# Will this change to a Trainium2 kernel pass its check?

The kernel runs 3 model parts in a row (qwen306, citri, f5) on the 8 cores of one Trainium2 chip. It is written with Tile and Bass and kept as a source tree under src/, which a build step joins into one file. The check builds it, runs it in the instruction-level simulator with the race detector on, and compares the outputs with a reference. The source before the change passes.

## The change

~~~diff
--- a/src/citri/config.py
+++ b/src/citri/config.py
@@ -8,6 +8,6 @@
 POSITIONS = 640
 EPS = 1e-6
 AHEAD = (3, 7)
-WARM = {"pool": (2, 4), "gate": (0, 6)}
+WARM = {"pool": (0, 2), "gate": (0, 6)}
 EDGE = 52
 
--- a/src/citri/gate.py
+++ b/src/citri/gate.py
@@ -27,15 +27,11 @@
         for i in range(CT):
             m = self.k.nc.tensor.matmul(self.acc, t["g16"][:, i : i + 1].to_broadcast([128, 128]), t[f"cy{i // 3}"][:, i % 3, :], start=False, stop=i == CT - 1)
         s.ends_at(s.pe(m), self.k.arena.psum[0], *(t[x] for x in ("cx0", "cx1", "cy0", "cy1", "g16", "dg1")), self.k.consts.ones)
-def gate(k, b, fill, during=None, behind=None):
+def gate(k, b, fill, behind=None):
     nc, t, c, ar = k.nc, k.t, k.consts, k.arena
     n = COLS[b]
     with Section(k, f"citri_gate{b}") as s:
-        if b:
-            during(s)
-            x, yb, rest = t["x1"][:, :, 2 : 2 + n], t["yb"][:, :, 0:n], t["cen"][:, :, 0:n]
-            ready = s.dve(nc.vector.tensor_tensor(out=rest, in0=yb, in1=x, op=ALU.add))
-        else:
+        if b == 0:
             last_column(k, s, 1)
             ahead = Ahead(k, s)
             s.sp.need(ahead.conv(0))
@@ -49,7 +45,10 @@
         z = ar.bank(4)[0:96, 16:17]
         s.dve.need(s.pe(chain(s, z, [(cols(w.t, i, 96), t["pool16"][:, i : i + 1]) for i in range(CT)])))
         m = s.dve(nc.vector.tensor_scalar(out=t["z16"][0:96, :], in0=z, scalar1=c.col(f"b_sq{b}")[0:96, :], scalar2=0.0, op0=ALU.add, op1=ALU.max))
-        if b == 0:
+        if b:
+            x, yb, rest = t["x1"][:, :, 2 : 2 + n], t["yb"][:, :, 0:n], t["cen"][:, :, 0:n]
+            ready = s.dve(nc.vector.tensor_tensor(out=rest, in0=yb, in1=x, op=ALU.add))
+        else:
             ahead.conv(1)
         s.pe.need(m)
         gate, at = ar.bank(4)[:, 24:30], c.where[f"b_ex{b}"][1]
--- a/src/f5/attention.py
+++ b/src/f5/attention.py
@@ -3,7 +3,7 @@
 from src.common.norm import rstd_diagonal, spread
 from src.common.order import Section
 from src.common.warm import warm
-from src.f5.setup import scale_weights
+from src.f5.setup import prepare, scale_weights
 from src.f5.config import EPS, KT, QT, SCALE, WARM, source
 ALU, ACT = mybir.AluOpType, mybir.ActivationFunctionType
 def centre(k):
@@ -14,17 +14,18 @@
 def norm(k, rows, fill):
     nc, f, ar = k.nc, k.f, k.arena
     with Section(k, "f5_norm") as s:
-        k.late.project(s, "up", 2, 4)
+        biases = prepare(k, s)
         sq = s.act(nc.scalar.activation(f["sq"][:, 0:6, :], f["hS"][:], ACT.Square))
         rest = rstd_diagonal(k, s, [f["sq"][:, i % 6, :] for i in range(KT)], [sq] * KT, 64, 1.0, EPS, 7, f["rs"], f["dg"])
         next(rest)
-        k.late.product(s, 2, 4)
-        take = rows(s)
+        biases()
+        k.late.project(s, "up", 2, 4)
         wide, m = spread(k, s, f["dg"], 64, 7, next(rest))
         s.act.need(m)
         m = s.act(nc.scalar.copy(f["rsS"][:], wide))
         s.ends_at(m, f["rsS"], f["sq"], ar.psum[3], f["hS"])
-        take()
+        k.late.product(s, 2, 4)
+        rows(s)()
         nc.scalar.preload_act_table(ACT.Exp)
         marks = [s.dve(nc.vector.tensor_scalar(out=f["xb"][:, i, :], in0=k.t["y1T"][:, source(i), 0:64], scalar1=f["mb"][:, i : i + 1], scalar2=None, op0=ALU.add)) for i in range(KT)]
         s.ends_at(marks[-1], f["xb"], f["mb"], k.t["y1T"])
--- a/src/f5/setup.py
+++ b/src/f5/setup.py
@@ -67,11 +67,14 @@
     for j in range(3):
         m = chain(s, acc[:, j : j + 1], [(cols(w[:, kk, :], j), f["sh16"][:, kk : kk + 1]) for kk in range(KT)])
     shifted = s.pe(m)
-    s.dve.need(derived(k, s), shifted)
-    for j, (n, scale) in enumerate((("q", 1.0), ("k", SCALE), ("v", 1.0))):
-        m = s.dve(nc.vector.tensor_scalar(out=f["bias"][:, j : j + 1], in0=acc[:, j : j + 1], scalar1=c.col(f"f5_b_{n}"), scalar2=scale, op0=ALU.add, op1=ALU.mult))
-    s.ends_at(m, f["bias"], k.arena.psum[1], c.cols[2])
+    derived(k, s)
     s.ends_at(shifted, f["sh16"], item.t)
+    def biases():
+        s.dve.need(shifted)
+        for j, (n, scale) in enumerate((("q", 1.0), ("k", SCALE), ("v", 1.0))):
+            m = s.dve(nc.vector.tensor_scalar(out=f["bias"][:, j : j + 1], in0=acc[:, j : j + 1], scalar1=c.col(f"f5_b_{n}"), scalar2=scale, op0=ALU.add, op1=ALU.mult))
+        s.ends_at(m, f["bias"], k.arena.psum[1], c.cols[2])
+    return biases
 def scale_weights(k, s):
     nc, f, m = k.nc, k.f, None
     item = k.stream.use(s, "fqkv")[0]
--- a/src/schedule.py
+++ b/src/schedule.py
@@ -70,7 +70,7 @@
         block(k, 1)
         k.stream.fill("fwo1")
         sums(k, x)
-        gate(k, 1, None, lambda s: setup.prepare(k, s), lambda s, i, ready: setup.mean(k, s, i, ready))
+        gate(k, 1, None, lambda s, i, ready: setup.mean(k, s, i, ready))
         f5_attention.centre(k)
         x.gather_each(entry[0], sem=1)
         f5_attention.norm(k, lambda s: citri_output.own_rows(k, s), "fup3")
~~~

## Review

The diff moves setup.prepare from gate 1 into norm of src/f5/attention.py and splits off a closure named biases. Which tiles, PSUM banks and waits do prepare and derived in src/f5/setup.py use?

~~~text
$ cat -n src/f5/setup.py | sed -n '1,80p'
1	from concourse import mybir
2	from src.common.mm import blocks, chain, cols, turn_blocks
3	from src.f5.config import GATE_A, GATE_M, KT, SCALE, SCALE_A, SCALE_M, SHIFT_A
4	ALU, ACT = mybir.AluOpType, mybir.ActivationFunctionType
5	def load(k, s):
6	    for j, n in enumerate(("f5_cos", "f5_sin")):
7	        m = s.dma(k.loads[2], k.f["cnat"][:, j], k.ins[n].rearrange("(i p) f -> p i f", p=128))
8	    s.ends_at(m, k.f["cnat"])
9	def tables(k, s):
10	    nc, f, ar = k.nc, k.f, k.arena
11	    a = s.pool(nc.gpsimd.memset(f["turn"][:], 0.0))
12	    b = s.pool(nc.gpsimd.memset(f["spread"][:], 0.0))
13	    s.pool.need(a, b)
14	    for odd, fill in ((1, 1.0), (0, -1.0)):
15	        half = f["turn"][:].rearrange("p (i e) -> p i e", e=2)[:, :, odd]
16	        turn = s.pool(nc.gpsimd.affine_select(out=half, in_=half, pattern=[[-2, 64]], compare_op=ALU.not_equal, fill=fill, base=odd - 1, channel_multiplier=1))
17	    wide = f["spread"][:].rearrange("p (h i e) -> p h i e", h=2, e=2)
18	    spread = s.pool(nc.gpsimd.affine_select(out=wide, in_=wide, pattern=[[0, 2], [-1, 32], [0, 2]], compare_op=ALU.not_equal, fill=1.0, base=0, channel_multiplier=1))
19	    s.dve.need(s.pe(turn_blocks(s, ar.bank16(7), [f["cnat"][:, j, i, :] for j in range(2) for i in range(4)])))
20	    m = s.dve(nc.vector.tensor_copy(f["c32"][:].rearrange("p j n -> p (j n)"), ar.bank16(7)[0:32, :]))
21	    for j, n in enumerate(("cosT", "sinT")):
22	        yield
23	        s.pe.need(m, spread)
24	        s.dve.need(s.pe(nc.tensor.matmul(ar.bank(7), f["spread"][:], f["c32"][:, j, :], start=True, stop=True)))
25	        m = s.dve(nc.vector.tensor_copy(f[n][:], ar.bank(7)))
26	    s.ends_at(turn, f["turn"])
27	    s.ends_at(m, f["spread"], f["cnat"], f["c32"], f["cosT"], f["sinT"], ar.psum[3])
28	def silu_cond(k, s):
29	    nc, f, cond = k.nc, k.f, k.consts.span("f5_cond")
30	    m = s.act(nc.scalar.activation(f["th"][:], cond, ACT.Tanh, scale=0.5))
31	    s.dve.need(m)
32	    m = s.dve(nc.vector.scalar_tensor_tensor(out=f["th"][:], in0=f["th"][:], scalar=1.0, in1=cond, op0=ALU.add, op1=ALU.mult))
33	    s.dve.need(m)
34	    m = s.dve(nc.vector.tensor_scalar(out=f["sc16"][:], in0=f["th"][:], scalar1=0.5, scalar2=None, op0=ALU.mult))
35	    s.ends_at(m, f["th"], f["sc16"], k.consts.cols[2])
36	    return m
37	def modulate(k, s, acc, ready):
38	    f = k.f
39	    s.pe.need(ready)
40	    w = [k.stream.use(s, f"fmod{j}") for j in range(2)]
41	    s.pe.need(*[loaded for _, loaded in w])
42	    for i in range(6):
43	        m = chain(s, acc[:, i : i + 1], [(cols(blocks(w[kk // 4][0].t, 4)[:, kk % 4, :], i), f["sc16"][:, kk : kk + 1]) for kk in range(KT)])
44	    last = s.pe(m)
45	    for j in range(2):
46	        k.stream.free(s, f"fmod{j}", last)
47	    s.ends_at(last, f["sc16"])
48	    return last
49	def keep(k, s, acc, done):
50	    s.dve.need(done)
51	    m = s.dve(k.nc.vector.tensor_tensor(out=k.f["modS"][:], in0=acc, in1=k.consts.span("f5_b_mod"), op=ALU.add))
52	    s.ends_at(m, k.f["modS"], k.consts.cols[2])
53	    return m
54	def derived(k, s):
55	    nc, f, c = k.nc, k.f, k.consts
56	    for j, (scale, gate, bias) in enumerate(((SCALE_A, GATE_A, "f5_b_o"), (SCALE_M, GATE_M, "f5_b_down"))):
57	        nc.vector.tensor_scalar(out=f["mod1"][:, 8 * j : 8 * j + 8], in0=f["mod"][:, 8 * scale : 8 * scale + 8], scalar1=1.0, scalar2=None, op0=ALU.add)
58	        m = s.dve(nc.vector.tensor_tensor(out=f["mb"][:, 8 * j : 8 * j + 8], in0=f["mod"][:, 8 * gate : 8 * gate + 8], in1=c.span(bias), op=ALU.mult))
59	    s.ends_at(m, f["mod"], f["mod1"], f["mb"], c.cols[2])
60	    return m
61	def prepare(k, s):
62	    nc, f, c = k.nc, k.f, k.consts
63	    item, loaded = k.stream.use(s, "fqkv")
64	    w, acc = blocks(item.t, KT), k.arena.bank(3)
65	    sh = s.dve(nc.vector.tensor_copy(f["sh16"][:], f["mod"][:, 8 * SHIFT_A : 8 * SHIFT_A + 8]))
66	    s.pe.need(loaded, sh)
67	    for j in range(3):
68	        m = chain(s, acc[:, j : j + 1], [(cols(w[:, kk, :], j), f["sh16"][:, kk : kk + 1]) for kk in range(KT)])
69	    shifted = s.pe(m)
70	    s.dve.need(derived(k, s), shifted)
71	    for j, (n, scale) in enumerate((("q", 1.0), ("k", SCALE), ("v", 1.0))):
72	        m = s.dve(nc.vector.tensor_scalar(out=f["bias"][:, j : j + 1], in0=acc[:, j : j + 1], scalar1=c.col(f"f5_b_{n}"), scalar2=scale, op0=ALU.add, op1=ALU.mult))
73	    s.ends_at(m, f["bias"], k.arena.psum[1], c.cols[2])
74	    s.ends_at(shifted, f["sh16"], item.t)
75	def scale_weights(k, s):
76	    nc, f, m = k.nc, k.f, None
77	    item = k.stream.use(s, "fqkv")[0]
78	    w, gain = blocks(item.t, KT), lambda i: f["mod1"][:, i : i + 1]
79	    for i in range(6):
80	        if i < 2:
~~~

prepare sums into bank(3), writes sh16, mod1, mb and bias, and ends psum[1]; derived marks mod, mod1, mb and cols[2]. Around the diff hunk in src/f5/attention.py, what do norm and its neighbours read or write among these, and in which order on each engine?

~~~text
$ cat -n src/f5/attention.py | sed -n '1,75p'
1	from concourse import mybir
2	from src.common.mm import blocks, chain, cols, turn_blocks
3	from src.common.norm import rstd_diagonal, spread
4	from src.common.order import Section
5	from src.common.warm import warm
6	from src.f5.setup import scale_weights
7	from src.f5.config import EPS, KT, QT, SCALE, WARM, source
8	ALU, ACT = mybir.AluOpType, mybir.ActivationFunctionType
9	def centre(k):
10	    nc, f, ar = k.nc, k.f, k.arena
11	    with Section(k, "f5_centre") as s:
12	        m = s.dve(nc.vector.scalar_tensor_tensor(out=f["hS"][:], in0=ar.bank(2)[:, 0:64].unsqueeze(1).to_broadcast([128, 6, 64]), scalar=-1.0, in1=k.t["y1T"][:, :, 0:64], op0=ALU.mult, op1=ALU.add))
13	        s.ends_at(m, f["hS"], ar.psum[1], k.t["y1T"])
14	def norm(k, rows, fill):
15	    nc, f, ar = k.nc, k.f, k.arena
16	    with Section(k, "f5_norm") as s:
17	        k.late.project(s, "up", 2, 4)
18	        sq = s.act(nc.scalar.activation(f["sq"][:, 0:6, :], f["hS"][:], ACT.Square))
19	        rest = rstd_diagonal(k, s, [f["sq"][:, i % 6, :] for i in range(KT)], [sq] * KT, 64, 1.0, EPS, 7, f["rs"], f["dg"])
20	        next(rest)
21	        k.late.product(s, 2, 4)
22	        take = rows(s)
23	        wide, m = spread(k, s, f["dg"], 64, 7, next(rest))
24	        s.act.need(m)
25	        m = s.act(nc.scalar.copy(f["rsS"][:], wide))
26	        s.ends_at(m, f["rsS"], f["sq"], ar.psum[3], f["hS"])
27	        take()
28	        nc.scalar.preload_act_table(ACT.Exp)
29	        marks = [s.dve(nc.vector.tensor_scalar(out=f["xb"][:, i, :], in0=k.t["y1T"][:, source(i), 0:64], scalar1=f["mb"][:, i : i + 1], scalar2=None, op0=ALU.add)) for i in range(KT)]
30	        s.ends_at(marks[-1], f["xb"], f["mb"], k.t["y1T"])
31	        s.ends_at(s.dve(nc.vector.memset(f["V"][:], 1.0)), f["V"])
32	        scale_weights(k, s)
33	        for half, bank in ((0, 5), (1, 3)):
34	            k.late.down(s, half, bank)
35	            if half:
36	                s.sp.need(k.late.marks["down", 1][1])
37	                k.stream.pump(s, fill)
38	            k.late.take(s, half, bank)
39	def qkv(k):
40	    with Section(k, "f5_qkv") as s:
41	        project_qkv(k, s)
42	def project_qkv(k, s):
43	    nc, f, c, ar = k.nc, k.f, k.consts, k.arena
44	    item, loaded = k.stream.use(s, "fqkv")
45	    s.pe.need(loaded)
46	    rstd = f["rsA"][:].rearrange("p r t -> p (r t)")
47	    biased, out = [], []
48	    def project(j, k0=0, k1=6):
49	        return chain(s, ar.bank(j), [(cols(blocks(item.t, KT)[:, kk, :], j), f["hA"][:, :, kk, :]) for kk in range(k0, k1)], first=not k0, more=k1 < 6)
50	    def bias(j, m, scale):
51	        s.dve.need(m)
52	        n = s.dve(nc.vector.tensor_tensor(out=f["qn"][:, j, :], in0=ar.bank(j), in1=rstd, op=ALU.mult))
53	        s.act.need(n)
54	        biased.append(s.act(nc.scalar.activation(f["qb"][:, j, :], f["qn"][:, j, :], ACT.Identity, bias=f["bias"][:, j : j + 1], scale=scale)))
55	        return n
56	    def turn(j):
57	        s.pe.need(biased[j])
58	        return s.pe(nc.tensor.matmul(ar.bank(3 + j), f["turn"][:], f["qb"][:, j, :], start=True, stop=True))
59	    def rope(j, turned):
60	        s.dve.need(biased[j])
61	        a = s.dve(nc.vector.tensor_tensor(out=f["t1"][:, j, :], in0=f["qb"][:, j, :], in1=f["cosT"][:], op=ALU.mult))
62	        s.dve.need(turned)
63	        b = s.dve(nc.vector.tensor_tensor(out=f["t2"][:, j, :], in0=ar.bank(3 + j), in1=f["sinT"][:], op=ALU.mult))
64	        s.dve.need(a, b)
65	        out.append(s.dve(nc.vector.tensor_tensor(out=f["qkT"][:, j, :], in0=f["t1"][:, j, :], in1=f["t2"][:, j, :], op=ALU.add)))
66	    ready = [s.pe(project(j)) for j in range(2)]
67	    s.sp.need(ready[0])
68	    k.stream.pump(s, "fdown1")
69	    for j, scale in enumerate((1.0, SCALE)):
70	        bias(j, ready[j], scale)
71	    project(2, 0, 3)
72	    turned = [turn(0)]
73	    ready.append(s.pe(project(2, 3, 6)))
74	    turned.append(turn(1))
75	    k.stream.free(s, "fqkv", ready[2])
~~~

norm now runs prepare before late.project(up, 2, 4) and biases between the two yields; late.down for half 1 names bank 3, the bank of prepare's acc. Where does k.late come from, which of its calls name banks, and where else do project and product stand?

~~~text
$ grep -rnE 'late\.|Late\(|def (project|product|down|take)\b|bank\(3|bank16\(3|bank\(2\)|bank\(b|psum\[1\]' src
src/citri/mix.py:24:        m = chain(s, cols(k.arena.bank(bank), i % 3, n), [(dg[:, j * CT + i, :], x(i)[:, j : j + n]) for j in range(TAPS)])
src/citri/mix.py:44:    m = chain(s, ar.bank(2)[:, 0:n], [(wide(j * CT + i), xc[:, i, j : j + n]) for i in range(CT) for j in range(TAPS)])
src/citri/mix.py:46:    m = s.act(nc.scalar.activation(t["mean"][:, 0:n], ar.bank(2)[:, 0:n], ACT.Copy, scale=-1.0 / C))
src/citri/mix.py:76:            k.late.project(s, "gate", 1, 7)
src/citri/mix.py:77:            k.late.silu(s, 0, 4)
src/citri/mix.py:78:            k.late.product(s, 0, 5)
src/citri/mix.py:79:            k.late.silu(s, 1, 7)
src/citri/mix.py:81:            k.late.project(s, "up", 1, 2)
src/citri/mix.py:91:        def project(g, tiles, k0=0, k1=CT):
src/citri/mix.py:112:        s.ends_at(spreaded, ar.psum[1])
src/citri/mix.py:117:            k.late.project(s, "gate", 2, 7)
src/citri/mix.py:181:                k.late.product(s, 1, 2)
src/citri/mix.py:182:                k.late.silu(s, 2, 7)
src/citri/output.py:11:    qwen = late.rows(k, s, 0, EARLY, 1)
src/citri/output.py:14:    def take():
src/schedule.py:32:    k.late = late.Late(k)
src/schedule.py:86:    late.finish(k)
src/qwen306/mlp.py:50:    s.ends_at(prod[-1], q["sil"], ar.psum[1], *([q["rb"]] if late else []))
src/qwen306/mlp.py:52:def down(k, s, hid, ready, groups, each):
src/qwen306/mlp.py:56:        return chain(s, cols(k.arena.bank(bank), m8 - c0, EARLY), pairs, [ready[kk // 4] for kk in range(k0, k1)], first=not k0, more=k1 < HT)
src/qwen306/mlp.py:95:            m = s.act(nc.scalar.copy(flat(part[:, at : at + c1 - c0, :]), ar.bank(bank)[:, 0 : EARLY * (c1 - c0)]))
src/qwen306/mlp.py:114:            acc = ar.bank(bank)[:, 0 : EARLY * (c1 - c0)].rearrange("p (k n) -> p k n", n=EARLY)
src/qwen306/mlp.py:121:        late.project(s, "gate", 0, 4)
src/qwen306/mlp.py:122:        late.project(s, "up", 0, 5)
src/qwen306/late.py:16:        return self.k.arena.bank(bank)[:, 0 : 4 * N]
src/qwen306/late.py:19:    def project(self, s, name, g, bank):
src/qwen306/late.py:24:            m = chain(s, cols(k.arena.bank(bank), i, N), [(cols(blocks(item.t, KT)[:, kk, :], i), h[:, :, kk, :]) for kk in range(KT)])
src/qwen306/late.py:37:    def product(self, s, g, bank):
src/qwen306/late.py:43:    def down(self, s, half, bank):
src/qwen306/late.py:48:            m = chain(s, cols(k.arena.bank(bank), i, N), pairs)
src/qwen306/late.py:53:    def take(self, s, half, bank):
src/qwen306/late.py:68:    def take():
src/qwen306/qkv.py:99:    def project(self, i, names="qkv"):
src/common/norm.py:11:    sums = k.arena.bank(bank)[0 : squares[0].shape[1], 0:1]
src/common/norm.py:29:    wide = k.arena.bank(bank)[:, 0:n]
src/common/warm.py:5:            m = k.nc.tensor.matmul(k.arena.bank(bank), cols[:, 0:128], cols, start=True, stop=True)
src/f5/mlp.py:21:def project(k, s):
src/f5/mlp.py:112:def down(k, s, gelu):
src/f5/mlp.py:116:    def product(i, k0=0, k1=HT):
src/f5/mlp.py:148:    s.ends_at(y[-1], f["xb"], f["mod"], f["y2T"], ar.psum[1], ar.psum[2], c.ident)
(56 lines in all)
~~~

k.late is late.Late of src/qwen306/late.py, whose project writes bank(bank) and whose product and down follow at lines 37 and 43. In that file, which waits, marks and stream items do project, product, down, take and rows hold?

~~~text
$ cat -n src/qwen306/late.py | sed -n '1,80p'
1	from concourse import mybir
2	from src.common.mm import blocks, chain, cols, turn_blocks
3	from src.common.order import Section
4	from src.qwen306.config import EARLY, HT, KT, LATE
5	ALU, ACT = mybir.AluOpType, mybir.ActivationFunctionType
6	N = 2 * LATE
7	class Late:
8	    def __init__(self, k):
9	        self.k, self.marks = k, {}
10	    def mark(self, s, key, mark):
11	        self.marks[key] = s, mark
12	        return mark
13	    def need(self, s, lane, *keys):
14	        lane.need(*(m for of, m in map(self.marks.get, keys) if of is s))
15	    def four(self, bank):
16	        return self.k.arena.bank(bank)[:, 0 : 4 * N]
17	    def sil(self, g):
18	        return self.k.q[f"silL{g % 2}"]
19	    def project(self, s, name, g, bank):
20	        k, h = self.k, self.k.q["h2L"]
21	        item, loaded = k.stream.use(s, f"{name}{g}")
22	        s.pe.need(loaded)
23	        for i in range(4):
24	            m = chain(s, cols(k.arena.bank(bank), i, N), [(cols(blocks(item.t, KT)[:, kk, :], i), h[:, :, kk, :]) for kk in range(KT)])
25	        m = self.mark(s, (name, g), s.pe(m))
26	        k.stream.free(s, f"{name}{g}", m)
27	        s.ends_at(m, h, k.arena.psum[bank // 2])
28	        return m
29	    def silu(self, s, g, bank):
30	        nc, sil = self.k.nc, self.sil(g)
31	        self.need(s, s.act, ("gate", g))
32	        m = s.act(nc.scalar.activation(sil[:], self.four(bank), ACT.Tanh, scale=0.5))
33	        s.dve.need(m)
34	        m = self.mark(s, ("silu", g), s.dve(nc.vector.scalar_tensor_tensor(out=sil[:], in0=sil[:], scalar=1.0, in1=self.four(bank), op0=ALU.add, op1=ALU.mult)))
35	        s.ends_at(m, sil, self.k.arena.psum[bank // 2])
36	        return m
37	    def product(self, s, g, bank):
38	        hid = self.k.q["hidL"]
39	        self.need(s, s.dve, ("up", g), ("silu", g))
40	        m = s.dve(self.k.nc.vector.scalar_tensor_tensor(out=hid[:, 4 * g : 4 * g + 4, :].rearrange("p k n -> p (k n)"), in0=self.sil(g)[:], scalar=0.5, in1=self.four(bank), op0=ALU.mult, op1=ALU.mult))
41	        s.ends_at(m, hid, self.sil(g), self.k.arena.psum[bank // 2])
42	        return m
43	    def down(self, s, half, bank):
44	        k, hid = self.k, self.k.q["hidL"]
45	        items = [k.stream.use(s, f"down{j}")[0].t for j in range(HT // 4)]
46	        for i in range(4):
47	            pairs = [(cols(blocks(items[kk // 4], 4)[:, kk % 4, :], 4 * half + i), hid[:, kk, :]) for kk in range(HT)]
48	            m = chain(s, cols(k.arena.bank(bank), i, N), pairs)
49	        m = self.mark(s, ("down", half), s.pe(m))
50	        for j in range(HT // 4):
51	            k.stream.free(s, f"down{j}", m)
52	        s.ends_at(m, hid)
53	    def take(self, s, half, bank):
54	        nc, q, four = self.k.nc, self.k.q, slice(4 * half, 4 * half + 4)
55	        acc = self.four(bank).rearrange("p (k n) -> p k n", k=4)
56	        self.need(s, s.act, ("down", half))
57	        m = s.act(nc.scalar.copy(q["partSL"][:, four, :], acc[:, :, LATE:N]))
58	        s.ends_at(m, q["partSL"])
59	        s.dve.need(m)
60	        m = s.dve(nc.vector.tensor_tensor(out=q["xL"][:, four, :], in0=acc[:, :, 0:LATE], in1=q["xL"][:, four, :], op=ALU.add))
61	        s.ends_at(m, q["xL"], self.k.arena.psum[bank // 2])
62	def rows(k, s, lo, hi, bank, ready=None):
63	    nc, q = k.nc, k.q
64	    s.pe.need(ready)
65	    wide = k.arena.bank16(bank)
66	    done = s.pe(turn_blocks(s, wide, [q["y0T"][:, kk, 0:hi] for kk in range(KT)]))
67	    s.ends_at(done, q["y0T"], k.consts.ident)
68	    def take():
69	        s.act.need(done)
70	        m = s.act(nc.scalar.copy(q["y0all"][lo:hi, 0], wide[lo:hi, :]))
71	        s.ends_at(m, q["y0all"], k.arena.psum[bank // 2])
72	        return m
73	    return take
74	def finish(k):
75	    nc, q = k.nc, k.q
76	    with Section(k, "qwen_late") as s:
77	        m = s.dve(nc.vector.tensor_tensor(out=q["y0T"][:, :, EARLY:128], in0=q["xL"][:], in1=q["partRL"][:], op=ALU.add))
78	        s.ends_at(m, q["xL"], q["partRL"])
79	        rows(k, s, 64, 128, 6, m)()
~~~

The search also gave src/common/norm.py lines 11 and 29 as bank users that norm reaches through rstd_diagonal and spread. Which bank holds the sums and the spread there, where do the generator's yields lie, and what does each engine wait for?

~~~text
$ cat -n src/common/norm.py | sed -n '1,50p'
1	from concourse import mybir
2	from src.common.warm import warm
3	ALU = mybir.AluOpType
4	def mean_over_width(k, s, acc, tiles, ready):
5	    for i, t in enumerate(tiles):
6	        s.pe.need(ready[i * len(ready) // len(tiles)] if ready else None)
7	        m = k.nc.tensor.matmul(acc, k.consts.ones[:], t, start=i == 0, stop=i == len(tiles) - 1)
8	    return s.pe(m)
9	def rstd_diagonal(k, s, squares, ready, n, back, eps, bank, rs, diag, idle=0, spare=None):
10	    nc, c = k.nc, k.consts
11	    sums = k.arena.bank(bank)[0 : squares[0].shape[1], 0:1]
12	    for i, t in enumerate(squares):
13	        s.pe.need(ready[i])
14	        m = nc.tensor.matmul(sums, t, c.ones[:, 0:1], start=i == 0, stop=i == len(squares) - 1)
15	    m = s.pe(m)
16	    s.ends_at(m, c.ones)
17	    s.dve.need(m)
18	    warm(k, s, idle, spare)
19	    m = s.dve(nc.vector.tensor_scalar(out=rs[0:n, :], in0=sums[0:n, :], scalar1=back, scalar2=eps, op0=ALU.mult, op1=ALU.add))
20	    s.pool.need(m)
21	    m = s.pool(nc.gpsimd.tensor_tensor(out=rs[0:n, :], in0=rs[0:n, :], in1=c.minus_half[0:n, :], op=ALU.pow))
22	    s.ends_at(m, c.minus_half)
23	    yield m
24	    s.dve.need(m)
25	    m = s.dve(nc.vector.tensor_scalar(out=diag[0:n, 0:n], in0=c.ident32[0:n, 0:n], scalar1=rs[0:n, :], scalar2=None, op0=ALU.mult))
26	    s.ends_at(m, rs, c.ident32)
27	    yield m
28	def spread(k, s, diag, n, bank, ready):
29	    wide = k.arena.bank(bank)[:, 0:n]
30	    s.pe.need(ready)
31	    m = s.pe(k.nc.tensor.matmul(wide, k.consts.ones32[0:n, :], diag[0:n, 0:n], start=True, stop=True))
32	    s.ends_at(m, diag, k.consts.ones32, k.arena.psum[bank // 2])
33	    return wide, m
34	def spread_rstd(k, s, squares, ready, n, back, eps, bank, rs, diag, idle=0, spare=None):
35	    _, m = rstd_diagonal(k, s, squares, ready, n, back, eps, bank, rs, diag, idle, spare)
36	    return spread(k, s, diag, n, bank, m)
~~~

project up 2 and product use bank(4), rstd_diagonal and spread bank 7, prepare bank(3); norm.py yields after the gpsimd power and after diag. The src/citri/gate.py hunk moves the sum into cen behind z16. What do the gate sections wait for, and where is WARM used?

~~~text
$ cat -n src/citri/gate.py | sed -n '1,80p'
1	from concourse import mybir
2	from src.citri.mix import conv, last_column, three
3	from src.common.mm import chain, cols
4	from src.common.order import Section
5	from src.common.warm import warm
6	from src.citri.config import AHEAD, COLS, CT, POSITIONS, WARM
7	ALU, ACT, AX = mybir.AluOpType, mybir.ActivationFunctionType, mybir.AxisListType
8	class Ahead:
9	    def __init__(self, k, s):
10	        self.k, self.s, self.acc, self.got = k, s, k.arena.bank(0)[:, 0 : COLS[1]], []
11	    def conv(self, g):
12	        k, s = self.k, self.s
13	        done = conv(k, s, 1, AHEAD[g], lambda i: k.t[f"y16{g}"][:, i % 3, :], g)
14	        s.act.need(done)
15	        self.got.append(s.act(k.nc.scalar.copy(k.t[f"cy{g}"][:], three(k.arena.bank(AHEAD[g]), COLS[1]))))
16	        s.ends_at(self.got[g], k.arena.psum[AHEAD[g] // 2])
17	        s.ends_at(done, k.t[f"y16{g}"])
18	        return done
19	    def mean(self):
20	        for name, first in (("cx", True), ("cy", False)):
21	            for i in range(CT):
22	                self.s.pe.need(None if first else self.got[i // 3])
23	                self.k.nc.tensor.matmul(self.acc, self.k.consts.ones[:], self.k.t[f"{name}{i // 3}"][:, i % 3, :], start=first and i == 0, stop=False)
24	    def gated(self, ready):
25	        s, t = self.s, self.k.t
26	        s.pe.need(ready)
27	        for i in range(CT):
28	            m = self.k.nc.tensor.matmul(self.acc, t["g16"][:, i : i + 1].to_broadcast([128, 128]), t[f"cy{i // 3}"][:, i % 3, :], start=False, stop=i == CT - 1)
29	        s.ends_at(s.pe(m), self.k.arena.psum[0], *(t[x] for x in ("cx0", "cx1", "cy0", "cy1", "g16", "dg1")), self.k.consts.ones)
30	def gate(k, b, fill, during=None, behind=None):
31	    nc, t, c, ar = k.nc, k.t, k.consts, k.arena
32	    n = COLS[b]
33	    with Section(k, f"citri_gate{b}") as s:
34	        if b:
35	            during(s)
36	            x, yb, rest = t["x1"][:, :, 2 : 2 + n], t["yb"][:, :, 0:n], t["cen"][:, :, 0:n]
37	            ready = s.dve(nc.vector.tensor_tensor(out=rest, in0=yb, in1=x, op=ALU.add))
38	        else:
39	            last_column(k, s, 1)
40	            ahead = Ahead(k, s)
41	            s.sp.need(ahead.conv(0))
42	            k.stream.pump(s, fill)
43	        warm(k, s, WARM["pool"][b], 6)
44	        total = m = s.dve(nc.vector.tensor_reduce(out=t["pool"][:], in_=t["parts"][:].rearrange("p r f -> p f r"), axis=AX.X, op=ALU.add))
45	        s.dve.need(m)
46	        m = s.dve(nc.vector.scalar_tensor_tensor(out=t["pool16"][:], in0=t["pool"][:], scalar=1.0 / POSITIONS, in1=c.span(f"b_down{b}"), op0=ALU.mult, op1=ALU.add))
47	        w, _ = k.stream.use(s, f"cse{b}")
48	        s.pe.need(m)
49	        z = ar.bank(4)[0:96, 16:17]
50	        s.dve.need(s.pe(chain(s, z, [(cols(w.t, i, 96), t["pool16"][:, i : i + 1]) for i in range(CT)])))
51	        m = s.dve(nc.vector.tensor_scalar(out=t["z16"][0:96, :], in0=z, scalar1=c.col(f"b_sq{b}")[0:96, :], scalar2=0.0, op0=ALU.add, op1=ALU.max))
52	        if b == 0:
53	            ahead.conv(1)
54	        s.pe.need(m)
55	        gate, at = ar.bank(4)[:, 24:30], c.where[f"b_ex{b}"][1]
56	        nc.tensor.matmul(gate, c.ident[:], c.cols16[:, at : at + CT], start=True, stop=False)
57	        for i in range(CT):
58	            m = nc.tensor.matmul(gate[:, i : i + 1], w.t[0:96, 576 + 128 * i : 704 + 128 * i], t["z16"][0:96, :], start=False, stop=i == CT - 1)
59	        last = s.pe(m)
60	        if b == 0:
61	            ahead.mean()
62	        warm(k, s, WARM["gate"][b], 6)
63	        s.act.need(last)
64	        ex = s.act(nc.scalar.activation(t["gate"][:], gate, ACT.Tanh, scale=0.5))
65	        s.dve.need(ex)
66	        if b:
67	            s.dve.need(ready)
68	            for i in range(CT):
69	                m = s.dve(nc.vector.scalar_tensor_tensor(out=t["y1T"][:, i, :], in0=yb[:, i, :], scalar=t["gate"][:, i : i + 1], in1=rest[:, i, :], op0=ALU.mult, op1=ALU.add))
70	                behind(s, i, m)
71	            s.ends_at(m, t["y1T"], t["x1"], t["yb"], t["cen"])
72	        else:
73	            m = s.dve(nc.vector.tensor_scalar(out=t["g1"][:], in0=t["gate"][:], scalar1=1.0, scalar2=None, op0=ALU.add))
74	            s.ends_at(m, t["g1"])
75	            s.act.need(ex)
76	            ahead.gated(s.act(nc.scalar.activation(t["g16"][:], t["gate"][:], ACT.Copy, scale=2.0**-10)))
77	        k.stream.free(s, f"cse{b}", last)
78	        s.ends_at(ex, ar.psum[2])
79	        s.ends_at(last, c.cols16, c.ident)
80	        s.ends_at(m, *(t[x] for x in ("pool", "pool16", "z16", "gate")), c.cols[1], c.cols[2])
~~~

The calls of late.py rest on a Section s with lanes, need and ends_at, and src/f5/attention.py line 4 imports Section from src.common.order. The changed prepare keeps no wait for the DVE mark of derived; what does a lane wait for by itself, and what does ends_at record?

~~~text
$ cat -n src/common/order.py | sed -n '1,80p'
1	from typing import NamedTuple
2	class Mark(NamedTuple):
3	    lane: object
4	    n: int
5	class Lane:
6	    def __init__(self, engine, sem):
7	        self.engine, self.sem, self.n, self.seen = engine, sem, 0, {}
8	    def __call__(self, inst):
9	        inst.then_inc(self.sem, 1)
10	        self.n += 1
11	        return Mark(self, self.n)
12	    def need(self, *marks):
13	        for m in marks:
14	            if m is not None and self.seen.get(m.lane, 0) < m.n:
15	                self.engine.wait_ge(m.lane.sem, m.n)
16	                self.seen[m.lane] = m.n
17	class Section:
18	    def __init__(self, kit, name):
19	        self.kit, self.name, nc = kit, name, kit.nc
20	        self.pe = Lane(nc.tensor, kit.sems["pe"])
21	        self.act = Lane(nc.scalar, kit.sems["act"])
22	        self.dve = Lane(nc.vector, kit.sems["dve"])
23	        self.pool = Lane(nc.gpsimd, kit.sems["pool"])
24	        self.sp = Lane(nc.sync, kit.sems["sp"])
25	        self.dmas, self.ends, self.done = {}, {}, {}
26	    def __enter__(self):
27	        self.guard = self.kit.tc.tile_critical(name=self.name, done=self.done)
28	        self.guard.__enter__()
29	        return self
30	    def dma(self, sem, out, in_, engine=None):
31	        lane = self.dmas.setdefault(id(sem), Lane(None, sem))
32	        (engine or self.kit.nc.sync).dma_start(out=out, in_=in_).then_inc(sem, 16)
33	        lane.n += 16
34	        return Mark(lane, lane.n)
35	    def ends_at(self, mark, *tensors):
36	        for t in tensors:
37	            self.ends[id(t)] = (t, mark)
38	    def __exit__(self, *exc):
39	        if exc[0] is None:
40	            for t, mark in self.ends.values():
41	                self.done.setdefault((mark.lane.sem, mark.n), []).append(t[:])
42	            for lane in (self.pe, self.act, self.dve, self.pool, self.sp, *self.dmas.values()):
43	                if lane.n:
44	                    self.done.setdefault((lane.sem, lane.n), [])
45	        return self.guard.__exit__(*exc)
~~~

The search showed that own_rows in src/citri/output.py reaches late.rows with bank 1, and in the changed norm both its halves are called together, behind product. Which banks, engines and waits do the two halves of own_rows hold?

~~~text
$ cat -n src/citri/output.py | sed -n '1,50p'
1	from concourse import mybir
2	from src.common import kit
3	from src.citri.config import CT
4	from src.common.mm import turn_blocks
5	from src.qwen306 import late
6	from src.qwen306.config import EARLY
7	from src.qwen306.output import put
8	ACT = mybir.ActivationFunctionType
9	def own_rows(k, s):
10	    nc, t, c, ar = k.nc, k.t, k.consts, k.arena
11	    qwen = late.rows(k, s, 0, EARLY, 1)
12	    turned = s.pe(turn_blocks(s, ar.bank16(6), [t["y1T"][:, i, :] for i in range(CT)]))
13	    s.ends_at(turned, c.ident)
14	    def take():
15	        qwen()
16	        s.act.need(turned)
17	        m = s.act(nc.scalar.copy(t["y1all"][0:88, 0], ar.bank16(6)[0:88, 0:768]))
18	        s.ends_at(m, t["y1all"], ar.psum[3])
19	    return take
20	def rows(k):
21	    y = k.t["y1all"]
22	    return [(y[lo:hi], y[lo:hi, 0]) for lo, hi in ((0, 64), (72, 88))]
23	def store(k):
24	    nc, t, out = k.nc, k.t, k.outs[1]
25	    with k.tc.If(k.rank(kit.SP) == 0):
26	        for first, n, slot in ((0, 64, 0), (512, 16, 72)):
27	            put(nc, out[first : first + 8 * n, :].rearrange("(r t) d -> t r d", t=n), t["y1all"][slot : slot + n])
~~~

Section gives a lane no wait of its own beyond need, and ends keeps the last mark per tensor. Open hazards: late.down names no wait for hidL, whose product now follows spread; mb and mod1 lost derived's wait; late.down for half 1 names bank 3, the bank of prepare's acc; fqkv may be scaled under prepare's read. What do scale_weights and mean wait for?

~~~text
$ cat -n src/f5/setup.py | sed -n '75,115p'
75	def scale_weights(k, s):
76	    nc, f, m = k.nc, k.f, None
77	    item = k.stream.use(s, "fqkv")[0]
78	    w, gain = blocks(item.t, KT), lambda i: f["mod1"][:, i : i + 1]
79	    for i in range(6):
80	        if i < 2:
81	            s.dve.need(m)
82	            m = s.dve(nc.vector.tensor_scalar(out=f["wt"][:], in0=w[:, i + 6, :], scalar1=gain(i + 6), scalar2=None, op0=ALU.mult))
83	            s.dve.need(m)
84	            m = s.dve(nc.vector.scalar_tensor_tensor(out=w[:, i, :], in0=w[:, i, :], scalar=gain(i), in1=f["wt"][:], op0=ALU.mult, op1=ALU.add))
85	        else:
86	            m = s.dve(nc.vector.tensor_scalar(out=w[:, i, :], in0=w[:, i, :], scalar1=gain(i), scalar2=None, op0=ALU.mult))
87	    s.ends_at(m, item.t, f["wt"], f["mod1"])
88	def mean(k, s, i, ready):
89	    s.pe.need(ready)
90	    for again in range(1 + (i < 2)):
91	        m = k.nc.tensor.matmul(k.arena.bank(2)[:, 0:64], k.consts.ones[:], k.t["y1T"][:, i, 0:64], start=i + again == 0, stop=i == 5)
92	    s.ends_at(s.pe(m), k.arena.psum[1], k.consts.ones)
~~~

src/citri/output.py shows PE transposes into banks 1 and 6 with no need before them. Between product and late.down stand rows, scale_weights and stream.use; which functions in src hold a tensor-lane wait, and where are the stream's use, free and pump and turn_blocks defined?

~~~text
$ grep -rnE 'pe\.need|def (use|free|pump|fill|turn_blocks|chain|warm)\b' src
src/citri/mix.py:42:    s.pe.need(own)
src/citri/mix.py:92:            s.pe.need(items[g][1])
src/citri/mix.py:119:            s.pe.need(spreaded)
src/citri/mix.py:154:            s.pe.need(summed[g], downs[g][1])
src/citri/mix.py:171:        s.pe.need(m)
src/citri/gate.py:22:                self.s.pe.need(None if first else self.got[i // 3])
src/citri/gate.py:26:        s.pe.need(ready)
src/citri/gate.py:48:        s.pe.need(m)
src/citri/gate.py:54:        s.pe.need(m)
src/qwen306/mlp.py:22:            s.pe.need(loaded, *([read[j - 2], prod[j - 2]] if j > 1 else []))
src/qwen306/late.py:22:        s.pe.need(loaded)
src/qwen306/late.py:64:    s.pe.need(ready)
src/qwen306/qkv.py:47:        s.pe.need(self.ev_t.get(i - 2))
src/qwen306/qkv.py:102:        s.pe.need(self.ev_t[i], self.ev_q.get(i - 3))
src/qwen306/qkv.py:106:            s.pe.need(self.scaled[name] if i >= EAGER else None)
src/qwen306/qkv.py:145:        s.pe.need(self.roped[i], self.ev_r.get(i - 1))
src/qwen306/oproj.py:47:    s.pe.need(xo)
src/common/mm.py:1:def chain(s, acc, pairs, ready=None, first=True, more=False):
src/common/mm.py:4:            s.pe.need(ready[i])
src/common/mm.py:11:def turn_blocks(s, bank, sources):
src/common/norm.py:6:        s.pe.need(ready[i * len(ready) // len(tiles)] if ready else None)
src/common/norm.py:13:        s.pe.need(ready[i])
src/common/norm.py:30:    s.pe.need(ready)
src/common/warm.py:1:def warm(k, s, n, bank):
src/common/stream.py:26:    def fill(self, last):
src/common/stream.py:29:    def pump(self, s, last, engine=None):
src/common/stream.py:50:    def use(self, s, name):
src/common/stream.py:54:    def free(self, s, name, mark):
src/common/consts.py:47:        s.pe.need(*ready)
src/common/attend.py:13:        self.s.pe.need(*ready)
src/common/attend.py:20:        s.pe.need(self.exp[2 * t], self.exp[2 * t + 1])
src/common/attend.py:23:            s.pe.need(*(self.back[o][b // 4] for o in (t - 1, t - 2) if o in self.back and len(self.back[o]) > b // 4))
src/common/attend.py:43:        s.pe.need(self.out.get(t - 2), *self.back[t], *(self.spare() if t == 1 else ()))
src/common/attend.py:46:                s.pe.need(*self.free(kt))
src/common/attend.py:55:        s.pe.need(self.scaled[t])
src/f5/mlp.py:27:    s.pe.need(*[x for _, x in wo])
src/f5/mlp.py:69:        s.pe.need(items[g][1])
src/f5/mlp.py:118:            s.pe.need(gelu[kk // 4], downs[kk // 4][1])
src/f5/mlp.py:122:        s.pe.need(y[part])
src/f5/mlp.py:132:            s.pe.need(gelu[1])
(53 lines in all)
~~~

scale_weights holds DVE waits and no PE wait; mean waits for the y1T mark given to it. The search lists no wait in late.down, and src/common/mm.py defines chain at line 1 and turn_blocks at line 11. Do chain without ready and turn_blocks leave the PE without a wait for product?

~~~text
$ cat -n src/common/mm.py | sed -n '1,30p'
1	def chain(s, acc, pairs, ready=None, first=True, more=False):
2	    for i, (lhs, rhs) in enumerate(pairs):
3	        if ready:
4	            s.pe.need(ready[i])
5	        m = s.kit.nc.tensor.matmul(acc, lhs, rhs, start=first and i == 0, stop=not more and i == len(pairs) - 1)
6	    return m
7	def blocks(t, k):
8	    return t[:].rearrange("p (k n) -> p k n", k=k)
9	def cols(ap, i, n=128):
10	    return ap[:, n * i : n * i + n]
11	def turn_blocks(s, bank, sources):
12	    at = 0
13	    for x in sources:
14	        rows, width = x.shape[1], x.shape[0]
15	        m = s.kit.nc.tensor.transpose(bank[0:rows, at : at + width], x, s.kit.consts.ident[0:width, 0:width])
16	        at += width
17	    return m
~~~

src/common/stream.py defines fill, pump, use and free at lines 26, 29, 50 and 54; late.down and project call use and free, and prepare calls use. Does use, free or pump put a wait on the PE, and does moving the fqkv use behind cse1 break an order that the stream keeps?

~~~text
$ cat -n src/common/stream.py | sed -n '1,75p'
1	from src.common.arena import BF16, P, RING
2	from src.common.order import Section
3	SEMS = 12
4	SHORT = 1024
5	class Item:
6	    def __init__(self, name, cols, parts, long):
7	        self.name, self.cols, self.parts, self.long = name, cols, parts, long
8	        self.at = self.t = self.sem = self.mark = self.section = self.freed = None
9	class Stream:
10	    def __init__(self, kit):
11	        self.kit = kit
12	        self.sems = [kit.tc.alloc_semaphore(f"ring{i}") for i in range(SEMS)]
13	        self.items, self.order, self.issued, self.head = {}, [], 0, 0
14	    def plan(self, loads, elsewhere={}, long=()):
15	        for name, cols, parts in loads:
16	            self.items[name] = item = Item(name, cols, parts, name in long)
17	            item.at, item.sem = elsewhere.get(name), self.sems[len(self.order) % SEMS]
18	            if item.at is None:
19	                item.at = self.head if self.head + 2 * cols <= RING else 0
20	                self.head = item.at + (2 * cols + 31) // 32 * 32
21	            item.t = self.kit.arena.at(f"w_{name}", [P, cols], BF16, item.at)
22	            self.order.append(item)
23	    def overwritten(self, item):
24	        end = item.at + 2 * item.cols
25	        return [o for o in self.order[: self.order.index(item)] if o.at < end and item.at < o.at + 2 * o.cols]
26	    def fill(self, last):
27	        with Section(self.kit, f"stream_{last}") as s:
28	            self.pump(s, last)
29	    def pump(self, s, last, engine=None):
30	        while self.issued < len(self.order):
31	            item = self.order[self.issued]
32	            self.issued += 1
33	            for before in self.overwritten(item):
34	                assert before.freed, f"{item.name} would overwrite {before.name}, still in use"
35	                if before.freed[0] is s:
36	                    s.sp.need(before.freed[1])
37	            for out, src in self.pieces(item):
38	                item.mark = s.dma(item.sem, out, src, engine)
39	            item.section = s
40	            s.ends_at(item.mark, item.t)
41	            if item.name == last:
42	                return item
43	    def pieces(self, item):
44	        for view, src in item.parts:
45	            out = view(item.t)
46	            n = out.shape[-1]
47	            halves = [(0, n // 2), (n // 2, n)] if 2 * n > SHORT and not item.long else [(0, n)]
48	            for c0, c1 in halves:
49	                yield out[..., c0:c1], src[..., c0:c1]
50	    def use(self, s, name):
51	        item = self.items[name]
52	        assert item.section is not None, f"{name} is not loaded yet"
53	        return item, (item.mark if item.section is s else None)
54	    def free(self, s, name, mark):
55	        self.items[name].freed = (s, mark)
56	        s.ends_at(mark, self.items[name].t)
~~~

chain without ready and turn_blocks add no wait, and use, free and pump put none on the PE; use asserts that an item is loaded and no order of use, so moving fqkv behind cse1 breaks nothing there. Product's write of hidL is thus left unordered with late.down's read. Does the check report that as a data race?

## Verdict

1. The change moves prepare from gate 1 into f5_norm, delays biases, puts late.product and rows behind spread, and shortens the warm-up.
2. mb, mod1: derived's marked DVE write precedes rs. The gpsimd power waits for rs (norm.py:20), and DVE waits for the power before diag (24). The later DVE readers, attention.py:29 and scale_weights, therefore follow. Closed.
3. fqkv: biases makes DVE wait for shifted, and scale_weights runs on DVE alone (setup.py:79-86). Closed.
4. Bank 3: biases precedes diag on DVE, and spread makes PE wait for diag (norm.py:30), so down half 1 follows the bias reads. Closed.
5. Gate 1: ready is still waited for (gate.py:67), and m is not overwritten before line 54. Closed on those lines. The placement of sh16, mod1, mb and bias in memory was not read and stays open; no sign of a clash was seen.
6. hidL: product writes groups 8 to 11 on DVE (late.py:40); down reads every kk on PE (47) with no need, and chain gets no ready. Before, product preceded diag on DVE, so spread's wait for diag ordered down behind it. Now product follows diag. After spread, PE meets rows with ready None, turn_blocks and stream.use, none of which waits. Nothing orders down's read after product's write.
7. This weighs most: the race detector likely reports hidL, even if the timing happens to give right values.

Forecast: data race.

## The check

~~~text
tile_stack_qwen306_citri_f5.py: 34 modules, 2129 lines
E   concourse.bass_interp.WorkerRaceCondition: Worker process crashed during simulation: 1 (exit code 1), 2 (exit code 1), 3 (exit code 1), 4 (exit code 1), 5 (exit code 1), 6 (exit code 1), 7 (exit code 1), 8 (exit code 1)
E   Worker 1 raised bass_rust.RaceCondition: Single-core race (core 0)
E   READ(timed_kernel/q_hidL_165) without proper synchronization with prior op WRITE(timed_kernel/q_hidL_165) which is DVE instruction #358, but this READ is only synchronized with DVE instructions through #357.
E   Prior Instruction I-5957 : DVE TensorScalarPtr wait:S[lane_act]>=155 out=[dt.bfloat16@timed_kernel/q_hidL_165_set+768:[[1152, 128], [1, 384]]] in=[dt.float32@timed_kernel/q_silL0_166_set:[[384, 128], [1, 384]], 0.5, dt.float32@pair2_set:[[1024, 128], [1, 384]]] op0=AluOpType.mult reverse0=False op1=AluOpType.mult reverse1=False apply_transpose=False is_tensor_scalar_addr=False is_scalar_tensor_tensor=True is_tensor_tensor_scan=False negate_second_output=False  update:S[lane_dve]++1 layer=timed_kernel
E   Current Instruction I-6005 :  PE Matmult out=[dt.float32@pair2_set+512:[[1024, 128], [1, 96]]] in=[dt.bfloat16@timed_kernel/q_hidL_165_set+768:[[1152, 128], [1, 96]], dt.bfloat16@timed_kernel/w_down2_272_set:[[4096, 128], [1, 128]]] start_tensor_calc=False stop_tensor_calc=False tile_size=(128, 128) tile_position=(0, 0)  layer=timed_kernel
E   Prior WRITE AP: PhysicalAccessPattern(ap=[[1152, 128], [1, 384]], offset=768, dtype=dt.bfloat16, dynamic_ap_info=None, memref='timed_kernel/q_hidL_165', memsetref='timed_kernel/q_hidL_165_set', shape_register=None, bass_ap=None)
E   Current READ AP: PhysicalAccessPattern(ap=[[1152, 128], [1, 96]], offset=768, dtype=dt.bfloat16, dynamic_ap_info=None, memref='timed_kernel/q_hidL_165', memsetref='timed_kernel/q_hidL_165_set', shape_register=None, bass_ap=None)
E   Shadow view of prior WRITE:2342
E   Shadow view of current READ:2369
E   Prior Instruction Traceback:
E     File "test_sim_stack_qwen306_citri_f5.py", line 1161, in test_tile_stack_qwen306_citri_f5
E       _rtest()
E     File "test_sim_stack_qwen306_citri_f5.py", line 867, in test_tile_stack_qwen306_citri_f5
E       _ret = tile_stack_qwen306_citri_f5_kernel(tc, ins, outs)
E     File "src/main.py:12, in tile_stack_qwen306_citri_f5_kernel
E       schedule__run(common_kit__Kit(tc, ins, outs, stack))
E     File "src/schedule.py:36, in schedule__run
E       schedule__citri(k)
E     File "src/schedule.py:76, in schedule__citri
E       f5_attention__norm(k, lambda s: citri_output__own_rows(k, s), "fup3")
E     File "src/f5/attention.py:27, in f5_attention__norm
E       k.late.product(s, 2, 4)
E     File "src/qwen306/late.py:40, in product
E       m = s.dve(self.k.nc.vector.scalar_tensor_tensor(out=hid[:, 4 * g : 4 * g + 4, :].rearrange("p k n -> p (k n)"), in0=self.sil(g)[:], scalar=0.5, in1=self.four(bank), op0=qwen306_late__ALU.mult, op1=qwen306_late__ALU.mult))
E   Current Instruction Traceback:
E     File "test_sim_stack_qwen306_citri_f5.py", line 1161, in test_tile_stack_qwen306_citri_f5
E       _rtest()
E     File "test_sim_stack_qwen306_citri_f5.py", line 867, in test_tile_stack_qwen306_citri_f5
E       _ret = tile_stack_qwen306_citri_f5_kernel(tc, ins, outs)
E     File "src/main.py:12, in tile_stack_qwen306_citri_f5_kernel
E       schedule__run(common_kit__Kit(tc, ins, outs, stack))
E     File "src/schedule.py:36, in schedule__run
E       schedule__citri(k)
E     File "src/schedule.py:76, in schedule__citri
E       f5_attention__norm(k, lambda s: citri_output__own_rows(k, s), "fup3")
E     File "src/f5/attention.py:35, in f5_attention__norm
E       k.late.down(s, half, bank)
E     File "src/qwen306/late.py:48, in down
E       m = common_mm__chain(s, common_mm__cols(k.arena.bank(bank), i, qwen306_late__N), pairs)
E     File "src/common/mm.py:5, in common_mm__chain
E       m = s.kit.nc.tensor.matmul(acc, lhs, rhs, start=first and i == 0, stop=not more and i == len(pairs) - 1)
E   caused by RuntimeError: in instruction I-6005: OpDebugInfo(OpDebugInfoData { op_name: None, tensorizer_id: None, filename: Some("tile_stack_qwen306_citri_f5.py"), lineno: Some(230), bass_funcname: Some("common_mm__chain"), kernel_name: Some("test_tile_stack_qwen306_citri_f5:timed_kernel"), 
E   (The other workers' errors are in this exception's `raised`, and on stderr.)
1 failed
~~~

## Finding the cause

The check answered yes: PE I-6005 in late.down reads hidL ordered only through DVE #357, while product's write is #358. Before the patch, one point left open stays to be looked at: where are sh16, mod1, mb and bias placed, and who else touches them?

~~~text
$ grep -rnE '"(sh16|mod1|mb|bias)"|hidL' src
src/citri/mix.py:107:            return s.dve(nc.vector.tensor_tensor(out=t["bias"][:, 4 * g : 4 * g + 4], in0=added, in1=c.span(f"b_up{b}")[:, 4 * g : 4 * g + 4], op=ALU.add))
src/citri/mix.py:132:                out = nc.scalar.activation(t["hid"][:, i, 0:n], pre[g][:, i % 4, :], ACT.Gelu_apprx_tanh, bias=t["bias"][:, i : i + 1])
src/citri/mix.py:136:        s.ends_at(gelu[2], t["bias"], t["cen"])
src/citri/plan.py:14:    "bias": (15616, [P, 12], F32),
src/qwen306/plan.py:46:    "hidL": (24416, [P, 12, 2 * LATE], BF16),
src/qwen306/late.py:38:        hid = self.k.q["hidL"]
src/qwen306/late.py:44:        k, hid = self.k, self.k.q["hidL"]
src/f5/mlp.py:59:        h.append(s.dve(nc.vector.tensor_tensor(out=f["h2"][:, a, 0:64], in0=f["cen"][:, a, :], in1=wide(f["mod1"][:, 8:16][:, a]), op=ALU.mult)))
src/f5/mlp.py:60:    xb = s.dve(nc.vector.tensor_tensor(out=f["xb"][:], in0=f["x2"][:], in1=f["mb"][:, 8:16].unsqueeze(2).to_broadcast([128, KT, 64]), op=ALU.add))
src/f5/mlp.py:61:    s.ends_at(h[1], f["mod1"])
src/f5/mlp.py:63:    s.ends_at(xb, f["x2"], f["mb"])
src/f5/setup.py:57:        nc.vector.tensor_scalar(out=f["mod1"][:, 8 * j : 8 * j + 8], in0=f["mod"][:, 8 * scale : 8 * scale + 8], scalar1=1.0, scalar2=None, op0=ALU.add)
src/f5/setup.py:58:        m = s.dve(nc.vector.tensor_tensor(out=f["mb"][:, 8 * j : 8 * j + 8], in0=f["mod"][:, 8 * gate : 8 * gate + 8], in1=c.span(bias), op=ALU.mult))
src/f5/setup.py:59:    s.ends_at(m, f["mod"], f["mod1"], f["mb"], c.cols[2])
src/f5/setup.py:65:    sh = s.dve(nc.vector.tensor_copy(f["sh16"][:], f["mod"][:, 8 * SHIFT_A : 8 * SHIFT_A + 8]))
src/f5/setup.py:68:        m = chain(s, acc[:, j : j + 1], [(cols(w[:, kk, :], j), f["sh16"][:, kk : kk + 1]) for kk in range(KT)])
src/f5/setup.py:71:    s.ends_at(shifted, f["sh16"], item.t)
src/f5/setup.py:75:            m = s.dve(nc.vector.tensor_scalar(out=f["bias"][:, j : j + 1], in0=acc[:, j : j + 1], scalar1=c.col(f"f5_b_{n}"), scalar2=scale, op0=ALU.add, op1=ALU.mult))
src/f5/setup.py:76:        s.ends_at(m, f["bias"], k.arena.psum[1], c.cols[2])
src/f5/setup.py:81:    w, gain = blocks(item.t, KT), lambda i: f["mod1"][:, i : i + 1]
src/f5/setup.py:90:    s.ends_at(m, item.t, f["wt"], f["mod1"])
src/f5/plan.py:16:    "mod1": (61024, [P, 16], F32),
src/f5/plan.py:17:    "mb": (61088, [P, 16], F32),
src/f5/plan.py:18:    "bias": (61152, [P, 3], F32),
src/f5/plan.py:20:    "sh16": (61216, [P, 8], BF16),
src/f5/attention.py:30:        marks = [s.dve(nc.vector.tensor_scalar(out=f["xb"][:, i, :], in0=k.t["y1T"][:, source(i), 0:64], scalar1=f["mb"][:, i : i + 1], scalar2=None, op0=ALU.add)) for i in range(KT)]
src/f5/attention.py:31:        s.ends_at(marks[-1], f["xb"], f["mb"], k.t["y1T"])
src/f5/attention.py:55:        biased.append(s.act(nc.scalar.activation(f["qb"][:, j, :], f["qn"][:, j, :], ACT.Identity, bias=f["bias"][:, j : j + 1], scale=scale)))
src/f5/attention.py:83:    s.ends_at(biased[2], f["bias"], f["qn"], f["qb"])
~~~

The search gives mod1, mb, bias and sh16 in src/f5/plan.py at bytes 61024 to 61216. Within f5_norm these now live together with sq, rs, dg, rsS, xb, V and wt. Do any of the offsets in this plan overlap?

~~~text
$ cat -n src/f5/plan.py | sed -n '1,60p'
1	from src.common.arena import BF16, F32, P
2	from src.f5.config import SENDS, WIDE
3	KEPT = {
4	    "turn": (5504, [P, P], BF16),
5	    "cosT": (6144, [P, 512], BF16),
6	    "sinT": (7168, [P, 512], BF16),
7	}
8	TABLE = {
9	    "cnat": (74240, [P, 2, 4, 32], BF16),
10	    "c32": (66048, [32, 2, 512], BF16),
11	    "spread": (68096, [32, P], BF16),
12	    "th": (16128, [P, 8], F32),
13	    "sc16": (16160, [P, 8], BF16),
14	    "modS": (60992, [P, 6], F32),
15	    "mod": (16192, [P, 48], F32),
16	    "mod1": (61024, [P, 16], F32),
17	    "mb": (61088, [P, 16], F32),
18	    "bias": (61152, [P, 3], F32),
19	    "rs": (61184, [P, 1], F32),
20	    "sh16": (61216, [P, 8], BF16),
21	    "wt": (43008, [P, 384], F32),
22	    "xb": (0, [P, 8, 64], F32),
23	    "cen": (2048, [P, 8, 64], F32),
24	    "nrm": (4096, [P, 8, 64], F32),
25	    "sq": (8192, [P, 8, 64], BF16),
26	    "hS": (9216, [P, 6, 64], BF16),
27	    "rsS": (9984, [P, 64], F32),
28	    "rsA": (2048, [P, 8, 64], F32),
29	    "hA": (53824, [P, 8, 6, 64], BF16),
30	    "qn": (36864, [P, 3, 512], F32),
31	    "qb": (16384, [P, 3, 512], BF16),
32	    "t1": (45056, [P, 2, 512], BF16),
33	    "t2": (47104, [P, 2, 512], BF16),
34	    "qkT": (63488, [P, 2, 512], BF16),
35	    "V": (65536, [P, 4, 2, 66], BF16),
36	    "dg": (70912, [P, 64], F32),
37	    "row": (20480, [P, 2, 128], BF16),
38	    "mix": (20992, [P, 2, 128], BF16),
39	    "peak": (21504, [P, 8], BF16),
40	    "rinv": (21536, [P, 8], F32),
41	    "probT": (8192, [P, 2, 1024], BF16),
42	    "mS": (12288, [P, 8, 64], BF16),
43	    "mA": (13312, [P, 8, 64], BF16),
44	    "x2": (17408, [P, 8, 64], F32),
45	    "h2": (61440, [P, 8, 66], BF16),
46	    "bup": (60928, [P, 16], F32),
47	    "hid": (67840, [P, 16, 64], BF16),
48	    "y2T": (69888, [P, 8, 64], BF16),
49	    "x16": (71168, [P, 8, 64], BF16),
50	    **{f"y2all{i}": (36864 + 16 * WIDE * i, [64, 8, WIDE], BF16) for i in range(SENDS)},
51	}
52	PLACES = {
53	    "fqkv": 0, "fup0": 15360, "fup1": 23552, "fwo0": 31744, "fwo1": 57344, "fup2": 65536, "fup3": 73728,
54	    "fdown0": 81920, "fdown1": 90112, "fdown2": 98304, "fdown3": 106496,
55	}
56	def loads(ins):
57	    def cut(k, a=0, b=None):
58	        return lambda t: t[:].rearrange("p (k n) -> p k n", k=k)[:, :, a:b]
59	    def rows(w):
60	        return w.rearrange("(k p) n -> p k n", p=P)
~~~

The plan of src/f5/plan.py gives places for the f5 tiles alone. Some tiles of the other two kernels that f5_norm touches or that outlive it lie in src/citri/plan.py and src/qwen306/plan.py. Which entries there begin at bytes 60000 to 61999?

~~~text
$ grep -rnE '\((60|61)[0-9]{3}, ' src
src/citri/plan.py:5:    "dg1": (61440, [P, 30, 128], BF16),
src/qwen306/plan.py:34:    "xo": (61952, [P, 1024], BF16),
src/f5/plan.py:14:    "modS": (60992, [P, 6], F32),
src/f5/plan.py:16:    "mod1": (61024, [P, 16], F32),
src/f5/plan.py:17:    "mb": (61088, [P, 16], F32),
src/f5/plan.py:18:    "bias": (61152, [P, 3], F32),
src/f5/plan.py:19:    "rs": (61184, [P, 1], F32),
src/f5/plan.py:20:    "sh16": (61216, [P, 8], BF16),
src/f5/plan.py:45:    "h2": (61440, [P, 8, 66], BF16),
src/f5/plan.py:46:    "bup": (60928, [P, 16], F32),
~~~

The plan answers no for the named tiles: mod1, mb, bias, rs and sh16 begin at 61024, 61088, 61152, 61184 and 61216 and end before the next begins, and the search shows no qwen306 or citri entry starting among them. Does a PE wait for product's mark before the down loop cure the race on hidL?

The race detector names PE I-6005, the down matmul of src/qwen306/late.py:48 reading hidL from offset 768 on, against DVE #358, the write of product(s, 2, 4) at late.py:40. The PE is ordered only through DVE #357. late.down has no need, and chain gets no ready list, so in the old norm the read was ordered indirectly: product preceded diag on DVE, and spread makes the PE wait for diag (src/common/norm.py:30). The change moved k.late.product to src/f5/attention.py:27, behind spread. Product therefore follows diag on DVE, and none of rows, scale_weights and stream.use gives the PE a later DVE wait. The move of that line set off the race; its mark is dropped there.

~~~diff
--- a/src/f5/attention.py
+++ b/src/f5/attention.py
@@ -24,13 +24,14 @@
         s.act.need(m)
         m = s.act(nc.scalar.copy(f["rsS"][:], wide))
         s.ends_at(m, f["rsS"], f["sq"], ar.psum[3], f["hS"])
-        k.late.product(s, 2, 4)
+        made = k.late.product(s, 2, 4)
         rows(s)()
         nc.scalar.preload_act_table(ACT.Exp)
         marks = [s.dve(nc.vector.tensor_scalar(out=f["xb"][:, i, :], in0=k.t["y1T"][:, source(i), 0:64], scalar1=f["mb"][:, i : i + 1], scalar2=None, op0=ALU.add)) for i in range(KT)]
         s.ends_at(marks[-1], f["xb"], f["mb"], k.t["y1T"])
         s.ends_at(s.dve(nc.vector.memset(f["V"][:], 1.0)), f["V"])
         scale_weights(k, s)
+        s.pe.need(made)
         for half, bank in ((0, 5), (1, 3)):
             k.late.down(s, half, bank)
             if half:
~~~

The race on hidL should go, since the PE now waits for product's DVE mark before the first down matmul. Product waits for nothing that the PE does after that point, so no deadlock is likely. The check likely passes, unless another race lay hidden behind this one.

~~~text
tile_stack_qwen306_citri_f5.py: 34 modules, 2130 lines
Relative error of output 0 in the simulator: 3.196e-03
Relative error of output 1 in the simulator: 3.697e-03
Relative error of output 2 in the simulator: 4.525e-03
1 passed
~~~

The fix was run again with one part left out at a time (lines of the changed kernel):
- src/f5/attention.py:27: needed; without it: E   NameError: name 'made' is not defined
- src/f5/attention.py:34: needed; without it: E   concourse.bass_interp.WorkerRaceCondition: Worker process crashed during simulation: 1 (exit code 1), 2 (exit code 1), 3 (exit code 1), 4 (exit code 1), 5 (exit code 1), 6 (exit code 1), 7 (exit c

## Why

In src/f5/attention.py the change moved k.late.product(s, 2, 4) behind spread. Product writes hidL[:, 8:12, :] on DVE, and late.down reads hidL on the PE without a need of its own. Before, product preceded diag on DVE, so spread's PE wait for diag (src/common/norm.py:30) also covered product. The changed kernel failed with RaceCondition: the PE read was synchronized with DVE only through #357, while product is #358. With s.pe.need(made) before the down loop the check passed; without that line a WorkerRaceCondition returned, whose printed text is cut before any tile is named. In these runs late.down's read of what this product wrote held where the PE had waited for product's own DVE mark or a later one (diag's, before the change), and raced where product came after the last DVE mark the PE had waited for.

Read before the verdict: src/f5/setup.py:1-80, src/f5/attention.py:1-75, src/qwen306/late.py:1-80, src/common/norm.py:1-50, src/citri/gate.py:1-80, src/common/order.py:1-80, src/citri/output.py:1-50, src/f5/setup.py:75-115, src/common/mm.py:1-30, src/common/stream.py:1-75.
